# Will this change to a Trainium2 kernel pass its check?

The kernel runs 3 model parts in a row (switch, bloom560, glmedge) on the 8 cores of one Trainium2 chip. It is written with Tile and Bass and kept as a source tree under src/, which a build step joins into one file. The check builds it, runs it in the instruction-level simulator with the race detector on, and compares the outputs with a reference. The source before the change passes.

## The change

~~~diff
--- a/src/bloom560/outproj.py
+++ b/src/bloom560/outproj.py
@@ -20,7 +20,7 @@
     return ticks
 def norm(k, ticks):
     nc, a, pe, v, s, dve, act = k.nc, k.a, k.pe, k.nc.vector, k.nc.scalar, k.dve, k.act
-    warm(k, 3, 5)
+    warm(k, 3, 8)
     for i, (lo, hi) in enumerate(HALVES):
         pe.wait(v, ticks[i])
         last = v.bn_stats(out=a.st2[:, i, :], in_=a.ps[:, lo:hi])
--- a/src/bloom560/sections.py
+++ b/src/bloom560/sections.py
@@ -20,7 +20,7 @@
         k.act.wait(k.nc.scalar, k.act(k.nc.scalar.activation(k.a.y0b[:, 767:768], k.a.zeros[:, 0:1], ACTF.Copy)))
         rest(k, "back")
         load.load_up(k, (2,))
-        warm(k, 4, 4)
+        warm(k, 4, 7)
         ticks = combine.combine(k)
         summed = prepare.bias_sums(k)
         front.norm(k, *ticks)
--- a/src/common/softmax.py
+++ b/src/common/softmax.py
@@ -130,6 +130,7 @@
         self.exp(n - 1)
         self.turn(n - 2)
         self.copy(n - 2)
+        warm(self.k, 1, 2)
         self.turn(n - 1, slice(0, 1))
         self.mix(n - 3)
         self.turn(n - 1, slice(1, 2))
--- a/src/switch/experts.py
+++ b/src/switch/experts.py
@@ -63,17 +63,13 @@
 def expand(k, hid, done):
     nc, a, pe, dve = k.nc, k.a, k.pe, k.dve
     dve.wait(nc.tensor, hid[FT - 1])
-    for (lo, hi), ready, banks in zip(WIDE, (done[:2], done[2:]), ((5, 6), (3, 3))):
+    for (lo, hi), ready, banks in zip(WIDE, (done[:2], done[2:]), ((5, 6), (3, 2))):
         for c, tick in ready:
             c.wait(nc.tensor, tick)
         for h in range(2):
-            out = a.bank(banks[h])[:, (hi - lo) * h * (lo > 0) : (hi - lo) * (h * (lo > 0) + 1)]
+            out = a.bank(banks[h])[:, 0 : hi - lo]
             last = chain(nc, out, ((a.expand[:, s, h, :], a.eo[:, s, lo:hi]) for s in range(2)))
-            if lo == 0:
-                eng, c, copy = (nc.vector, dve, nc.vector.tensor_copy) if h else (nc.scalar, k.act, nc.scalar.copy)
-                pe.wait(eng, pe(last))
-                c(copy(a.back[:, h, lo:hi], out))
-        if lo:
-            pe.wait(nc.scalar, pe(last))
-            k.act(nc.scalar.copy(a.back[:, :, lo:hi], a.bank(3).rearrange("p (h f) -> p h f", h=2)))
+            eng, c, copy = (nc.vector, dve, nc.vector.tensor_copy) if h else (nc.scalar, k.act, nc.scalar.copy)
+            pe.wait(eng, pe(last))
+            c(copy(a.back[:, h, lo:hi], out))
 
--- a/src/switch/sections.py
+++ b/src/switch/sections.py
@@ -135,5 +135,5 @@
         for _ in aside:
             pass
         experts.expand(k, hid, experts.down(k, hid, tail, got_down))
-        warm(k, 2, 12)
+        warm(k, 4, 14)
 
~~~

## Review

The diff changes the arguments of warm in three files, adds a call of it in src/common/softmax.py, and changes a PSUM bank in the second pass of expand. Where is warm defined, and with which bank numbers is it called over src/?

~~~text
$ grep -rnE 'warm\(|def bank|\.bank\(' src
src/bloom560/sections.py:23:        warm(k, 4, 4)
src/bloom560/sections.py:40:        warm(k, 3, 6)
src/bloom560/sections.py:60:        warm(k, 2, 4)
src/bloom560/mlp.py:12:        out = [a.bank(3 + m)[:, 0:128] if first else a.bank(number)[:, 128 * m : 128 * m + 128] for m in range(4)]
src/bloom560/mlp.py:28:    out = a.bank((2, 7)[half]) if side else a.ps[:, lo:hi]
src/bloom560/mlp.py:47:            out, w = a.bank(4 + half)[32 * (m % 4) : 32 * (m % 4) + 32, :], getattr(a, f"wd2_{m // 4}")
src/bloom560/mlp.py:54:    k.dve(k.nc.vector.tensor_tensor((k.a.pp_0, k.a.pp_1)[half][:], k.a.bank((2, 7)[half]), k.a.brow2[:, 1, lo:hi], op=ALU.add), by=2)
src/bloom560/front.py:24:        zt = a.bank(2 + i, dtype=BF)[:, 0:384]
src/bloom560/front.py:30:    warm(k, 4, 12)
src/bloom560/outproj.py:23:    warm(k, 3, 5)
src/bloom560/outproj.py:40:        zt = a.bank(bank, dtype=BF).rearrange("p (i t) -> p i t", t=128)
src/bloom560/prepare.py:38:    columns.turn(k, a.bank(7))
src/bloom560/prepare.py:40:        out = a.bank(5)[:, m : m + 1]
src/bloom560/prepare.py:49:    dve.wait(v, dve(v.tensor_copy(a.cols[:], a.bank(7).bitcast(BF)[:, 0 : columns.NT])))
src/bloom560/prepare.py:51:    dve.wait(v, dve(v.tensor_tensor(a.bias2[:, 0:3], a.bank(5)[:, 0:3], a.cols[:, at : at + 3], op=ALU.add)))
src/bloom560/qkv.py:13:        out = a.bank(self.banks[m])[:, 256 * b : 256 * b + 256].rearrange("p (r j) -> p r j", r=8)
src/bloom560/qkv.py:20:        cols, bank, head_a, head_b = slice(512 * c, 512 * c + 512), a.bank(self.banks[m]), slice(0, 64), slice(64, 128)
src/bloom560/qkv.py:37:        vt = a.bank(self.banks[TURNED], dtype=BF)[:, 0:512]
src/switch/experts.py:9:        outs = {t: a.bank(bank)[:, 256 * (t % 2) : 256 * (t % 2) + SLOTS] for t in tiles}
src/switch/experts.py:28:        out, cols = a.bank((6, 5, 4, 7)[m % 4]), slice(m, None, FT)
src/switch/experts.py:49:        first, second = a.bank(low)[:, 0 : hi - lo], a.bank(high)[:, 0 : hi - lo]
src/switch/experts.py:70:            out = a.bank(banks[h])[:, (hi - lo) * h * (lo > 0) : (hi - lo) * (h * (lo > 0) + 1)]
src/switch/experts.py:78:            k.act(nc.scalar.copy(a.back[:, :, lo:hi], a.bank(3).rearrange("p (h f) -> p h f", h=2)))
src/switch/fallback.py:9:    turned = a.bank(2, dtype=BF)[:, 0:768]
src/switch/fallback.py:16:    nc, a, ins, out = k.nc, k.a, k.ins, k.a.bank(3)
src/switch/sections.py:23:        warm(k, 3, 12)
src/switch/sections.py:38:        sixes = columns.turn_sixes(k, a.bank(1))
src/switch/sections.py:43:        gain = columns.copy_sixes(k, a.bank(1), sixes)
src/switch/sections.py:44:        warm(k, 3, 5)
src/switch/sections.py:111:        warm(k, 6, 2)
src/switch/sections.py:112:        rows = columns.turn_rest(k, a.bank(7)[:, 420:])
src/switch/sections.py:114:        columns.copy_rest(k, a.bank(7)[:, 420:], rows)
src/switch/sections.py:115:        warm(k, 6, 6)
src/switch/sections.py:126:        warm(k, 6, 5)
src/switch/sections.py:138:        warm(k, 2, 12)
src/switch/route.py:17:    nc, a, ps = k.nc, k.a, k.a.bank(7)
src/switch/route.py:23:    nc, a, v, dve, pe, ps = k.nc, k.a, k.nc.vector, k.dve, k.pe, k.a.bank(7)
src/switch/route.py:70:    bank = a.bank(7, dtype=BF)
src/switch/front.py:46:                last = nc.tensor.transpose(a.bank(TURNED[c // 2], dtype=BF)[:, at : at + 128], a.x1all[:, i, c::KT], a.ident[:])
src/switch/front.py:54:            out, in_, g = a.h1t[:, c, 512 * n : 512 * n + 512], a.bank(TURNED[b], dtype=BF)[:, 512 * (c % 2) :][:, 0:512], six(a, "switch_g_a", c)
(71 lines in all)
~~~

The grep was cut at 40 lines; it gave call sites such as warm(k, 4, 4) and warm(k, 2, 12), but not the definition of warm. The diff calls warm from src/common/softmax.py too. What does common/warm.py, the likely home of the name, write, and into which bank?

~~~text
$ cat -n src/common/warm.py | sed -n '1,30p'
1	from src.common.kernel import ACTF
2	def warm(k, bank, n):
3	    out = k.a.bank(bank) if isinstance(bank, int) else bank
4	    for _ in range(n):
5	        k.nc.tensor.matmul(out, k.a.zeros[:, 0:128], k.a.zeros[:], start=True, stop=True)
6	def touch(k, pe="", act="", dve="", bank=7, spare=6):
7	    nc, column = k.nc, k.a.first_column
8	    for name in pe.split():
9	        nc.tensor.matmul(k.a.bank(bank)[0:1, 0:1], column(name), k.a.zeros[:, 0:1], start=True, stop=True)
10	    for names, eng, c, row in ((act, nc.scalar, k.act, 0), (dve, nc.vector, k.dve, 32)):
11	        cells = [column(name) for name in names.split()] + ([] if spare is None else [k.a.bank(spare)[row : row + 1, 0:1]])
12	        for cell in cells:
13	            rows = slice(0, 128) if cell.shape[0] == 128 else slice(row, row + 1)
14	            last = eng.activation(cell, k.a.zeros[rows, 0:1], ACTF.Copy) if eng is nc.scalar else eng.memset(cell, 0.0)
15	        c.wait(eng, c(last))
16	    return k.dve.n
~~~

The diff moves the second half of expand from bank 3 alone to banks 3 and 2. In src/switch/experts.py, which banks and which waits does the code before expand use for down and hidden?

~~~text
$ cat -n src/switch/experts.py | sed -n '1,80p'
1	from src.common.columns import six
2	from src.common.kernel import ACTF, ALU, chain
3	from src.switch.config import FT, KT, SLOTS
4	from src.switch.outproj import WIDE
5	def compaction(k):
6	    nc, a, pe = k.nc, k.a, k.pe
7	    ticks = []
8	    for bank, tiles in ((2, (0, 1)), (3, (2, 3)), (4, (4,)), (7, (5,))):
9	        outs = {t: a.bank(bank)[:, 256 * (t % 2) : 256 * (t % 2) + SLOTS] for t in tiles}
10	        for t in tiles:
11	            last = chain(nc, outs[t], ((a.sent_in[:, h, t::KT], a.compact[:, h, 0:SLOTS]) for h in range(2)))
12	        on_act = bank in (2, 4)
13	        eng, c = (nc.scalar, k.act) if on_act else (nc.vector, k.dve)
14	        pe.wait(eng, pe(last))
15	        for t in tiles:
16	            scale = six(a, "switch_g_m", t)
17	            ins = nc.scalar.activation(a.hc[:, t, :], outs[t], ACTF.Copy, scale=scale) if on_act else nc.vector.tensor_scalar_mul(a.hc[:, t, :], outs[t], scale)
18	            ticks.append((c, c(ins)))
19	    return ticks
20	def gate_up(k, ready, aside):
21	    nc, a, pe, dve, v, s = k.nc, k.a, k.pe, k.dve, k.nc.vector, k.nc.scalar
22	    ticks = []
23	    def arriving():
24	        for t, (c, tick) in enumerate(ready):
25	            c.wait(nc.tensor, tick)
26	            yield a.w_e_gate[:, t, 0::FT], a.hc[:, t, :]
27	    for m in range(FT):
28	        out, cols = a.bank((6, 5, 4, 7)[m % 4]), slice(m, None, FT)
29	        if m >= 4:
30	            dve.wait(nc.tensor, ticks[m - 4])
31	        if m:
32	            chain(nc, out[:, 0:SLOTS], ((a.w_e_gate[:, t, cols], a.hc[:, t, :]) for t in range(KT)))
33	        else:
34	            for t, (w, x) in enumerate(arriving()):
35	                nc.tensor.matmul(out[:, 0:SLOTS], w, x, start=t == 0, stop=t == KT - 1)
36	        tick = pe(chain(nc, out[:, 256 : 256 + SLOTS], ((a.w_e_up[:, t, cols], a.hc[:, t, :]) for t in range(KT))))
37	        pe.wait(s, tick)
38	        if m >= 2:
39	            dve.wait(s, ticks[m - 2])
40	        k.act.wait(v, k.act(s.activation(a.relu1[:, m % 2, :], out[:, 0:SLOTS], ACTF.Relu)))
41	        ticks.append(dve(v.tensor_tensor(a.hid1[:, m, 0:SLOTS], a.relu1[:, m % 2, :], out[:, 256 : 256 + SLOTS], op=ALU.mult)))
42	        next(aside, None)
43	    return ticks
44	def down(k, hid, zeros, got):
45	    nc, a, pe = k.nc, k.a, k.pe
46	    k.pool.wait(nc.tensor, zeros)
47	    done = []
48	    for (lo, hi), low, high in zip(WIDE, (2, 3), (4, 7)):
49	        first, second = a.bank(low)[:, 0 : hi - lo], a.bank(high)[:, 0 : hi - lo]
50	        for m in range(FT):
51	            k.dve.wait(nc.tensor, hid[m])
52	            if lo == 0 and m % 4 == 0:
53	                nc.tensor.wait_ge(*got[m // 4])
54	            last = nc.tensor.matmul(first, a.hid1[:, m, 0:128], a.w_e_down[:, m, lo:hi], start=m == 0, stop=m == FT - 1)
55	        pe.wait(nc.scalar, pe(last))
56	        done.append((k.act, k.act(nc.scalar.copy(a.eo[:, 0, lo:hi], first))))
57	        for m in range(FT):
58	            part = second[64 * (m % 2) : 64 * (m % 2) + 64, :]
59	            last = nc.tensor.matmul(part, a.hid1[:, m, 128:192], a.w_e_down[:, m, lo:hi], start=m < 2, stop=m >= FT - 2)
60	        pe.wait(nc.vector, pe(last))
61	        done.append((k.dve, k.dve(nc.vector.tensor_copy(a.eo[:, 1, lo:hi], second))))
62	    return done
63	def expand(k, hid, done):
64	    nc, a, pe, dve = k.nc, k.a, k.pe, k.dve
65	    dve.wait(nc.tensor, hid[FT - 1])
66	    for (lo, hi), ready, banks in zip(WIDE, (done[:2], done[2:]), ((5, 6), (3, 3))):
67	        for c, tick in ready:
68	            c.wait(nc.tensor, tick)
69	        for h in range(2):
70	            out = a.bank(banks[h])[:, (hi - lo) * h * (lo > 0) : (hi - lo) * (h * (lo > 0) + 1)]
71	            last = chain(nc, out, ((a.expand[:, s, h, :], a.eo[:, s, lo:hi]) for s in range(2)))
72	            if lo == 0:
73	                eng, c, copy = (nc.vector, dve, nc.vector.tensor_copy) if h else (nc.scalar, k.act, nc.scalar.copy)
74	                pe.wait(eng, pe(last))
75	                c(copy(a.back[:, h, lo:hi], out))
76	        if lo:
77	            pe.wait(nc.scalar, pe(last))
78	            k.act(nc.scalar.copy(a.back[:, :, lo:hi], a.bank(3).rearrange("p (h f) -> p h f", h=2)))
~~~

The diff adds warm(self.k, 1, 2) between copy(n - 2) and turn(n - 1). In src/common/softmax.py, which banks hold live scores, transposes or mixed outputs at that point?

~~~text
$ cat -n src/common/softmax.py | sed -n '1,80p'
1	from src.common.arena import BF
2	from src.common.kernel import ACTF, ALU
3	from src.common.warm import warm
4	COLUMNS = (slice(0, 65), slice(65, 130))
5	def spread(half, i, n, turned):
6	    if n == 4:
7	        return [(half.rearrange("p s (b j) -> p b s j", b=2), turned.rearrange("p (b s j) -> p b s j", b=2, s=8))]
8	    pairs, at = [], 0
9	    while n:
10	        m, b, s = 2 - i % 2 if n > 1 else 1, i // 2, 4 * (i % 2)
11	        pairs.append((half[:, s : s + 4 * m, 32 * b : 32 * b + 32], turned[:, at : at + 128 * m].rearrange("p (s j) -> p s j", j=32)))
12	        i, n, at = i + m, n - m, at + 128 * m
13	    return pairs
14	class Units:
15	    key = values = s = p = pt = nat = negm = rec = back = None
16	    units = on_dve = ()
17	    fill = ()
18	    def __init__(self, k):
19	        self.k, self.t, self.last = k, {}, len(self.units) - 1
20	    def wait(self, engine, *key):
21	        counter, tick = self.t[key]
22	        counter.wait(engine, tick)
23	    def place(self, u):
24	        return self.units[u][1] % 4
25	    def mixed(self, u):
26	        return (6 + u // 4 % 2 if u < self.last else 7 - u // 4 % 2), self.place(u)
27	    def halves(self, u):
28	        n = self.units[u][2] // 128
29	        mid = (n + 1) // 2 if u == self.last else n
30	        return [(i, lo, hi, bank) for i, lo, hi, bank in ((0, 0, mid, 4 + u % 2), (1, mid, n, 0)) if lo < hi]
31	    def score(self, u):
32	        k, nc, (head, tile, n) = self.k, self.k.nc, self.units[u]
33	        if u >= 2:
34	            self.wait(nc.tensor, "max", u - 2)
35	        out = k.a.bank(2 * (u % 2), 2)
36	        if u in self.fill:
37	            warm(k, 2 * (u % 2), 1)
38	        for x in range(0, n, 512):
39	            last = nc.tensor.matmul(out[:, x : min(n, x + 512)], self.q(head, tile), self.key[:, x : min(n, x + 512)], start=True, stop=True)
40	        self.t["score", u] = k.pe, k.pe(last)
41	    def maximum(self, u):
42	        k, v, (head, tile, n) = self.k, self.k.nc.vector, self.units[u]
43	        self.wait(v, "score", u)
44	        if u >= 2:
45	            self.wait(v, "exp", u - 2, 0)
46	        self.t["max", u] = k.dve, k.dve(v.tensor_tensor_reduce(
47	            out=self.s[:, u % 2, 0:n], in0=k.a.bank(2 * (u % 2), 2)[:, 0:n], in1=self.bias(head, tile, n), scale=-1.0, scalar=3.0e38,
48	            op0=ALU.add, op1=ALU.min, accum_out=self.negm[:, u : u + 1],
49	        ))
50	    def exp(self, u):
51	        k, s = self.k, self.k.nc.scalar
52	        self.wait(s, "max", u)
53	        if u >= 2:
54	            self.wait(s, "turn", u - 2, 0)
55	        for i, lo, hi, _ in self.halves(u):
56	            x = slice(128 * lo, 128 * hi)
57	            self.t["exp", u, i] = k.act, k.act(s.activation(self.p[:, u % 2, x], self.s[:, u % 2, x], ACTF.Exp, bias=self.negm[:, u : u + 1], scale=-1.0))
58	    def turn(self, u, only=slice(None)):
59	        k, nc = self.k, self.k.nc
60	        for i, lo, hi, bank in self.halves(u)[only]:
61	            self.wait(nc.tensor, "exp", u, i)
62	            if u >= 2:
63	                self.wait(nc.tensor, *(("max", u - 1) if i else ("copy", u - 2, 0)))
64	            for j in range(lo, hi):
65	                last = nc.tensor.transpose(k.a.bank(bank, dtype=BF)[:, 128 * (j - lo) : 128 * (j - lo) + 128], self.weights(self.p[:, u % 2, :], j), k.a.ident[:])
66	            self.t["turn", u, i] = k.pe, k.pe(last)
67	    def copy(self, u):
68	        k, nc = self.k, self.k.nc
69	        on_dve = u in self.on_dve or u == self.last
70	        eng, c, copy = (nc.vector, k.dve, nc.vector.tensor_copy) if on_dve else (nc.scalar, k.act, nc.scalar.copy)
71	        for i, lo, hi, bank in self.halves(u):
72	            self.wait(eng, "turn", u, i)
73	            if u >= 2 and not i:
74	                self.wait(eng, "mix", u - 2)
75	            self.t["copy", u, i] = c, c(copy(self.pt[:, u % 2, 128 * lo : 128 * hi], k.a.bank(bank, dtype=BF)[:, 0 : 128 * (hi - lo)]))
76	    def mix(self, u):
77	        k, nc, (bank, place), taken = self.k, self.k.nc, self.mixed(u), COLUMNS[self.units[u][0]]
78	        if u % 4 == 0 and u >= 8:
79	            self.wait(nc.tensor, "sent", u - 8)
80	        if u == self.last:
~~~

The first grep listed warm(k, 2, 12) at src/switch/sections.py:138 after expand. Which matmuls and which banks stand before and after expand in this file, so that bank 2 and bank 4 can be judged?

~~~text
$ cat -n src/switch/sections.py | sed -n '80,140p'
80	        second_k = qkv.project(k, qkv.K, 1, x)
81	        k.pool.wait(nc.tensor, got_w[qkv.V])
82	        qkv.project_v(k, 0, x, range(2))
83	        k.pool.wait(nc.vector, first)
84	        own = qkv.own(k, 0, queries)
85	        keys.append(qkv.keys(k, 1, second_k, on_act=True))
86	        for ticket in got_b:
87	            nc.vector.wait_ge(*ticket)
88	        attention.Attention(k, x, ones, {0: [*keys, (k.dve, own)]}, late).run()
89	def dispatch(k):
90	    a = k.a
91	    with section(
92	        k, "switch_dispatch",
93	        pe="ps ident selg compact xo got1a got1b wo1 sel h1 zeros below mown owner mine ones split blocks nrowb six eight sloperow",
94	        act="ps zeros junk_s rr h1",
95	        dve="ps gown mown rank sel pos16 selg gall mall sums mine owner split nrow nrowb cnt row16 val compact count comb expand h1 rr colv ba2 bx2",
96	    ):
97	        rest(k, "mix1b")
98	        bloom_load.load_qkv(k)
99	        masked = route.masks(k)
100	        outproj.begin(k)
101	        touch(k, pe="wo1", act="sent", dve="h1", bank=6, spare=5)
102	        counted = route.count(k, masked)
103	        outproj.project_own(k, 0)
104	        route.sender(k, counted)
105	        outproj.project_own(k, 1)
106	        route.gated(k)
107	        ready = route.receiver(k)
108	        outproj.select(k, outproj.project_shared(k))
109	        finished(k, k.act, "sent")
110	        finished(k, k.dve, "sent")
111	        warm(k, 6, 2)
112	        rows = columns.turn_rest(k, a.bank(7)[:, 420:])
113	        route.turn(k, ready)
114	        columns.copy_rest(k, a.bank(7)[:, 420:], rows)
115	        warm(k, 6, 6)
116	def expert(k):
117	    nc, a = k.nc, k.a
118	    with section(
119	        k, "switch_experts",
120	        pe="ps sent_in compact hc w_e_gate w_e_up hid1 w_e_down expand eo zeros",
121	        act="ps zeros colv hc relu1 eo back wraw2 wqkv2",
122	        dve="ps colv cnt ncmax flag hc relu1 hid1 eo back alibi2 wqkv2 wext2",
123	        pool="hid1 alibi2",
124	    ):
125	        touch(k, pe="compact", act="hc relu1", dve="hid1", spare=5)
126	        warm(k, 6, 5)
127	        tail = k.pool(nc.gpsimd.memset(a.hid1[:, :, experts.SLOTS :], 0.0))
128	        rest(k, "sent")
129	        got_down = load.load_expert(k, "down")
130	        bloom_load.load_out_projection(k)
131	        bloom_load.load_up(k, (0, 1))
132	        ready = experts.compaction(k)
133	        aside = chain(prepare.alongside(k), route.overflow(k))
134	        hid = experts.gate_up(k, ready, aside)
135	        for _ in aside:
136	            pass
137	        experts.expand(k, hid, experts.down(k, hid, tail, got_down))
138	        warm(k, 2, 12)
~~~

warm writes a full bank with no wait; even units score within banks 0 and 1, odd ones within 2 and 3, and maximum reads them. Hazard A: warm on bank 1 before maximum of an even last unit ends. Hazard B: banks 2, 3 and 4 around expand. Hazard C: the copies into the second range of back are now split over two counters. What order does run in src/common/softmax.py give?

~~~text
$ cat -n src/common/softmax.py | sed -n '80,150p'
80	        if u == self.last:
81	            self.wait(nc.tensor, "sent", u - 7)
82	        out, v, n = k.a.bank(bank)[:, 128 * place : 128 * place + 65], self.values[:].rearrange("p j h e -> p j (h e)"), self.units[u][2] // 128
83	        for i, lo, hi, _ in self.halves(u):
84	            self.wait(nc.tensor, "copy", u, i)
85	            for j in range(lo, hi):
86	                last = nc.tensor.matmul(out, self.pt[:, u % 2, 128 * j : 128 * j + 128], v[:, j, taken], start=j == 0, stop=j == n - 1)
87	        self.t["mix", u] = k.pe, k.pe(last)
88	    def places(self, first, n):
89	        lo = min(self.mixed(u)[1] for u in range(first, first + n))
90	        return slice(lo, lo + n)
91	    def normalize(self, first, n):
92	        k, v, at = self.k, self.k.nc.vector, self.places(first, n)
93	        out = k.a.bank(self.mixed(first)[0]).rearrange("p (u e) -> p u e", u=4)[:, at, :]
94	        self.wait(v, "mix", first + n - 1)
95	        k.dve.wait(v, k.dve(v.reciprocal(self.rec[:, at], out[:, :, 64])))
96	        self.t["nat", first] = k.dve, k.dve(v.tensor_tensor(self.nat[:, at, :], out[:, :, 0:64], self.rec[:, at].unsqueeze(2).broadcast_to([128, n, 64]), op=ALU.mult))
97	    def send(self, first, n, on_act=False):
98	        k, nc, at, head = self.k, self.k.nc, self.places(first, n), self.units[first][0]
99	        self.wait(nc.tensor, "nat", first)
100	        turned = k.a.bank(self.mixed(first)[0], dtype=BF)[0:64, 0:512]
101	        for u in range(at.start, at.stop):
102	            last = nc.tensor.transpose(turned[:, 128 * u : 128 * u + 128], self.nat[:, u, :], self.back[:])
103	        eng, c = (nc.scalar, k.act) if on_act else (nc.vector, k.dve)
104	        k.pe.wait(eng, k.pe(last))
105	        for out, in_ in self.sent(first // 4, at.start, n, turned[:, 128 * at.start : 128 * at.stop], on_act):
106	            last = self.deliver(eng, head, out, in_, on_act)
107	        self.t["sent", first] = c, c(last)
108	    def deliver(self, eng, head, out, in_, on_act):
109	        return eng.copy(out, in_) if on_act else eng.tensor_copy(out, in_)
110	    def run(self, beside):
111	        n = self.last + 1
112	        for step in range(n):
113	            at = lambda place: beside[step, place]() if (step, place) in beside else None
114	            self.score(step)
115	            self.maximum(step)
116	            if step >= 1:
117	                self.exp(step - 1)
118	            at("score")
119	            if step >= 2:
120	                self.turn(step - 2)
121	                self.copy(step - 2)
122	            at("turn")
123	            if step >= 3:
124	                self.mix(step - 3)
125	            at("mix")
126	            if step % 4 == 2 and step >= 6:
127	                self.normalize(step - 6, 4)
128	            if step % 4 == 3 and step >= 7:
129	                self.send(step - 7, 4, on_act=step == n - 1)
130	        self.exp(n - 1)
131	        self.turn(n - 2)
132	        self.copy(n - 2)
133	        self.turn(n - 1, slice(0, 1))
134	        self.mix(n - 3)
135	        self.turn(n - 1, slice(1, 2))
136	        self.copy(n - 1)
137	        warm(self.k, 1, 1)
138	        self.mix(n - 2)
139	        self.normalize(n - 4, 3)
140	        self.mix(n - 1)
141	        self.send(n - 4, 3, on_act=True)
142	        self.normalize(n - 1, 1)
143	        self.send(n - 1, 1)
144	        warm(self.k, 1, 5)
~~~

The expand change makes the vector engine write half 1 of the second range of back, where the scalar engine wrote both halves of that range. Who reads a.back and with which wait, what units do the attention classes have, where is zeros set, and how does section order engines?

~~~text
$ grep -rnE 'a\.back|\bunits\b|\bWIDE\b|HALVES =|def section|def finished|def rest|zeros = |zeros\[:\]|"zeros"|Units\)|class Attention|fallback\.|\bback = ' src
src/bloom560/outproj.py:6:HALVES = ((0, 512), (512, 1024))
src/bloom560/attention.py:3:class Attention(Units):
src/bloom560/attention.py:5:    units = [(h, i, 128 * i + 128) for h, tiles in order for i in tiles]
src/bloom560/attention.py:12:        self.s, self.p, self.pt, self.nat, self.negm, self.rec, self.back = a.s2, a.p2, a.pt2, a.nat2, a.negm2, a.rec2, a.ident
src/switch/experts.py:4:from src.switch.outproj import WIDE
src/switch/experts.py:48:    for (lo, hi), low, high in zip(WIDE, (2, 3), (4, 7)):
src/switch/experts.py:66:    for (lo, hi), ready, banks in zip(WIDE, (done[:2], done[2:]), ((5, 6), (3, 3))):
src/switch/experts.py:75:                c(copy(a.back[:, h, lo:hi], out))
src/switch/experts.py:78:            k.act(nc.scalar.copy(a.back[:, :, lo:hi], a.bank(3).rearrange("p (h f) -> p h f", h=2)))
src/switch/fallback.py:6:from src.switch.outproj import WIDE
src/switch/fallback.py:26:    for lo, hi in WIDE:
src/switch/fallback.py:35:        for lo, hi in WIDE:
src/switch/outproj.py:6:WIDE = ((0, 512), (512, 768))
src/switch/outproj.py:8:    for lo, hi in WIDE:
src/switch/outproj.py:11:    lo, hi = WIDE[i]
src/switch/outproj.py:17:    for lo, hi in WIDE:
src/switch/outproj.py:26:    for i, (lo, hi) in enumerate(WIDE):
src/switch/outproj.py:41:    for lo, hi in WIDE[::-1]:
src/switch/attention.py:4:class Attention(Units):
src/switch/attention.py:5:    units = [(0, i, 1024) for i in range(8)] + [(1, i, 1024) for i in range(4)]
src/switch/attention.py:12:        self.s, self.p, self.pt, self.nat, self.negm, self.rec, self.back = a.s1, a.p1, a.pt1, a.nat1, a.negm1, a.rec1, a.flip
src/switch/combine.py:1:from src.switch.outproj import WIDE
src/switch/combine.py:5:    for lo, hi in WIDE:
src/switch/combine.py:7:            last = nc.tensor.matmul(a.ps[:, lo:hi], a.comb[:, h, :], a.back_in[:, h, lo:hi], start=False, stop=h == 1, skip_group_check=True)
src/schedule.py:19:        exchange(k, [(a.back_in[:], a.back[:])], rearrange=ROWS, sizes=dict(j=16))
src/common/warm.py:5:        k.nc.tensor.matmul(out, k.a.zeros[:, 0:128], k.a.zeros[:], start=True, stop=True)
src/common/stream.py:28:def rest(k, name):
src/common/order.py:16:def finished(k, counter, *names, before=0):
src/common/order.py:19:def section(k, name, **uses):
src/common/constants.py:14:    ("zeros", [512], BF),
src/common/constants.py:24:    g.memset(a.zeros[:], 0.0)
src/common/exchange.py:24:            peer, back = (get_cc_xor_peer_info(x, 1, node_id_4=arm.node_id_4) for x in (arm.logical, arm.logical ^ 1))
src/common/softmax.py:15:    key = values = s = p = pt = nat = negm = rec = back = None
src/common/softmax.py:16:    units = on_dve = ()
src/common/softmax.py:19:        self.k, self.t, self.last = k, {}, len(self.units) - 1
src/common/softmax.py:24:        return self.units[u][1] % 4
src/common/softmax.py:28:        n = self.units[u][2] // 128
src/common/softmax.py:32:        k, nc, (head, tile, n) = self.k, self.k.nc, self.units[u]
src/common/softmax.py:42:        k, v, (head, tile, n) = self.k, self.k.nc.vector, self.units[u]
src/common/softmax.py:77:        k, nc, (bank, place), taken = self.k, self.k.nc, self.mixed(u), COLUMNS[self.units[u][0]]
(42 lines in all)
~~~

run in src/common/softmax.py places the new warm after turn(n-2); src/switch/attention.py:5 gives 12 units, so the last is 11, on banks 2 and 3. The bloom list needs its order. The grep found section in src/common/order.py:19. By what are the users of one name ordered between sections?

~~~text
$ cat -n src/common/order.py | sed -n '1,60p'
1	from contextlib import contextmanager
2	class Counter:
3	    def __init__(self, tc, name, engine):
4	        self.sem, self.engine, self.n = tc.alloc_semaphore(name), engine, 0
5	        self.seen = {}
6	    def __call__(self, ins, by=1):
7	        ins.then_inc(self.sem, by)
8	        self.n += by
9	        return self.n
10	    def wait(self, engine, tick):
11	        if tick > self.seen.get(engine, 0):
12	            engine.wait_ge(self.sem, tick)
13	            self.seen[engine] = tick
14	    def reset(self):
15	        self.n, self.seen = 0, {}
16	def finished(k, counter, *names, before=0):
17	    k.early.setdefault((counter.sem, counter.n - before), []).extend(getattr(k.a, x)[:] for x in names)
18	@contextmanager
19	def section(k, name, **uses):
20	    counters = dict(pe=k.pe, act=k.act, dve=k.dve, pool=k.pool)
21	    for c in counters.values():
22	        c.reset()
23	    k.stream.reset()
24	    k.early, done = {}, {}
25	    with k.tc.tile_critical(name=name, done=done):
26	        yield
27	        for which, names in uses.items():
28	            c = counters[which]
29	            assert c.n, (name, which)
30	            done.setdefault((c.sem, c.n), []).extend(getattr(k.a, x)[:] for x in names.split())
31	        for key, tensors in (*k.early.items(), *k.stream.done.items()):
32	            done.setdefault(key, []).extend(tensors)
~~~

The grep found the other Units class at src/bloom560/attention.py:3, with units built from order. Is the number of units even, so that the last one scores outside bank 1, and what do its beside entries put near the new warm?

~~~text
$ cat -n src/bloom560/attention.py | sed -n '1,45p'
1	from src.bloom560.qkv import K, Q, TURNED, V, Projection
2	from src.common.softmax import Units, spread
3	class Attention(Units):
4	    order = [(0, range(0, 4)), (1, range(0, 4)), (0, range(4, 8)), (1, range(7, 3, -1))]
5	    units = [(h, i, 128 * i + 128) for h, tiles in order for i in tiles]
6	    on_dve = (1, 3, 5, 7, 9, 13)
7	    fill = range(10, 16)
8	    def __init__(self, k, projections):
9	        super().__init__(k)
10	        a, self.projections = k.a, projections
11	        self.key, self.values = a.k2, a.v2
12	        self.s, self.p, self.pt, self.nat, self.negm, self.rec, self.back = a.s2, a.p2, a.pt2, a.nat2, a.negm2, a.rec2, a.ident
13	    def wait_for(self, c, *what):
14	        for m in what:
15	            for counter, tick in self.projections[c].ticks[m]:
16	                counter.wait(self.k.nc.tensor, tick)
17	    def score(self, u):
18	        if u % 8 == 0:
19	            self.wait_for(u // 8, Q, K)
20	        if u == 9:
21	            self.wait_for(1, TURNED)
22	        super().score(u)
23	    def turn(self, u, *only):
24	        if u == 1:
25	            self.wait_for(0, V)
26	        super().turn(u, *only)
27	    def mix(self, u):
28	        if u % 8 == 0:
29	            self.wait_for(u // 8, TURNED)
30	        super().mix(u)
31	    def q(self, head, tile):
32	        return (self.k.a.qb2 if head else self.k.a.qa2)[:, 128 * tile : 128 * tile + 128]
33	    def bias(self, head, tile, n):
34	        return self.k.a.alibi2[:, head, 1024 - n : 1024]
35	    def weights(self, p, j):
36	        return p[:, 128 * j : 128 * j + 128]
37	    def sent(self, g, i, n, turned, on_act):
38	        return spread(self.k.a.mix2[64 * (g % 2) : 64 * (g % 2) + 64, :, 64 * (g // 2) : 64 * (g // 2) + 64], i, n, turned)
39	def attention(k):
40	    one, two = Projection(k, 0, (1, 0, 5, 7)), Projection(k, 1, (1, 3, 3, 3))
41	    for m in (K, Q, V):
42	        one.project(m, 0)
43	    for m in (K, Q, V):
44	        one.project(m, 1)
45	        one.take(m)
~~~

The grep showed the send of a.back at src/schedule.py:19. Since expand now finishes on both engines, what waits stand between expert and that exchange, and which section follows it on bank 2, 3 or 4?

~~~text
$ cat -n src/schedule.py | sed -n '1,50p'
1	from concourse import mybir
2	from src.bloom560 import sections as bloom
3	from src.common.exchange import Blocks, Rows, exchange, on_rank0, relay
4	from src.glmedge import mlp as glm_mlp
5	from src.glmedge import sections as glm
6	from src.switch import sections as switch
7	from src.switch.fallback import fallback, read_flag
8	HEADS, ROWS = "R p S t -> S p R t", "R (S j) a f -> S (R j) a f"
9	def run(k):
10	    a = k.a
11	    y0, y1 = Rows(k, [a.y0b], k.outs[0]), Rows(k, [a.y1b_0, a.y1b_1], k.outs[1])
12	    y2 = Blocks(k, glm_mlp.pieces(k), a.y2all, k.outs[2])
13	    with k.tc.manual_schedule():
14	        switch.attend(k)
15	        exchange(k, [(a.got1a[0:64], a.mix1a[0:64]), (a.got1b[64:128], a.mix1b[64:128])], rearrange=HEADS)
16	        switch.dispatch(k)
17	        exchange(k, [(a.sent_in[:], a.sent[:])], rearrange=ROWS, sizes=dict(j=16))
18	        switch.expert(k)
19	        exchange(k, [(a.back_in[:], a.back[:])], rearrange=ROWS, sizes=dict(j=16))
20	        fallback(k, read_flag(k))
21	        bloom.begin(k)
22	        quarters = enumerate((a.zall2_0, a.zall2_1, a.zall2_2, a.zall2_3))
23	        exchange(k, [(out[:].rearrange("p r k t -> p r (k t)"), a.z2t[:, b, :, :].rearrange("p k t -> p (k t)")) for b, out in quarters], repeat="R p f -> S p R f")
24	        bloom.attend(k)
25	        y0.own()
26	        exchange(k, [(a.got2[:], a.mix2[:])], rearrange=HEADS)
27	        bloom.project(k)
28	        outs = [a.h3p[:], a.prq3[0:32, :], a.pr_0[:], a.x4n[:], a.pr_1[:]]
29	        with relay(k, outs, [y0.moves()]) as to:
30	            to.swap([(a.h3p[:], a.h3t[:])])
31	            to.move(y0.moves())
32	            bloom.neighbour(k)
33	            to.swap([(a.prq3[0:32, :], a.pq3[32:64, :])])
34	            to.swap([(a.pr_0[:], a.pp_0[:])])
35	            bloom.rows(k)
36	            to.send(a.x4n[:], a.z4[1:32:2, :], repeat="R j f -> S (R j) f")
37	            to.settle()
38	            to.swap([(a.pr_1[:], a.pp_1[:])])
39	        bloom.feed(k)
40	        on_rank0(k, y0.store)
41	        parts = [(getattr(a, f"parts3_{n}")[:], getattr(a, f"part3_{n}")[:]) for n in range(len(glm_mlp.PIECES))]
42	        with relay(k, [out for out, _ in parts], [y1.moves(0), y1.moves(1), y2.moves()]) as to:
43	            to.move(y1.moves(0))
44	            on_rank0(k, lambda: y1.store(0))
45	            glm.feed(k)
46	            to.move(y1.moves(1))
47	            on_rank0(k, lambda: (y1.store(1), y1.own()))
48	            for part in parts:
49	                to.send(*part, rearrange="R (S j) f -> S (R j) f", sizes=dict(j=16))
50	            glm.finish(k)
~~~

Order: done takes the final act and dve counts for back and ps, so hazard C is covered; bloom has 16 units, the last being 15, which closes A there. Hazard D: warm at a section's end carries no tick. What comes next on banks 2 and 4 in bloom's begin, and what surrounds warm(k, 4, 4), reached from the diff and src/schedule.py:21?

~~~text
$ cat -n src/bloom560/sections.py | sed -n '1,62p'
1	from src.bloom560 import attention, front, load, mlp, outproj, prepare
2	from src.bloom560.config import FT
3	from src.common.kernel import ACTF
4	from src.common.norm import LN_EXP
5	from src.common.order import finished, section
6	from src.common.stream import rest
7	from src.common.warm import touch, warm
8	from src.glmedge import front as glm_front
9	from src.glmedge import load as glm_load
10	from src.glmedge import mlp as glm_mlp
11	from src.switch import combine
12	def begin(k):
13	    with section(
14	        k, "bloom_norm",
15	        pe="ps comb back_in ident z2 zeros vrows vquads wraw2 ba2 wext2 bx2",
16	        act="ps zeros y0b mv2 z2t",
17	        dve="ps y0b st2 mv2 z2 cols bias2",
18	    ):
19	        touch(k, pe="comb", act="z2t", dve="y0b z2")
20	        k.act.wait(k.nc.scalar, k.act(k.nc.scalar.activation(k.a.y0b[:, 767:768], k.a.zeros[:, 0:1], ACTF.Copy)))
21	        rest(k, "back")
22	        load.load_up(k, (2,))
23	        warm(k, 4, 4)
24	        ticks = combine.combine(k)
25	        summed = prepare.bias_sums(k)
26	        front.norm(k, *ticks)
27	        finished(k, k.dve, "z2t")
28	        prepare.biases(k, summed)
29	def attend(k):
30	    with section(
31	        k, "bloom_attention",
32	        pe="ps ident wqkv2 zall2_0 zall2_1 zall2_2 zall2_3 vt2 qa2 qb2 k2 p2 pt2 v2 nat2 zeros",
33	        act="ps zeros bias2 qa2 vt2 v2 s2 negm2 p2 pt2 mix2",
34	        dve="ps bias2 qa2 qb2 k2 v2 alibi2 negm2 s2 pt2 rec2 nat2 mix2",
35	        pool="pick3 sum3",
36	    ):
37	        glm_front.constants(k)
38	        touch(k, pe="wqkv2", act="qa2 vt2 v2 p2", dve="k2 qb2 s2 mix2")
39	        prepare.pad(k)
40	        warm(k, 3, 6)
41	        rest(k, "z2t")
42	        load.load_up(k, (3,))
43	        load.load_row_biases(k)
44	        load.load_down(k, range(4))
45	        glm_load.load_gate(k, range(EARLIER))
46	        attention.attention(k)
47	EARLIER = 1
48	def project(k):
49	    nc = k.nc
50	    with section(
51	        k, "bloom_outproj",
52	        pe="ps zeros ones brow2 ident y0b got2 wo2 z3 hid2 wu2_0 wu2_1 wu2_2 wu2_3 wd2_0 wd2_1",
53	        act="ps zeros mv2 shift2 z3 colv hid2 cols",
54	        dve="ps st2 mv2 shift2 z3 colv x3r brow2",
55	    ):
56	        touch(k, pe="wo2 wu2_0 wu2_1 wu2_2 wu2_3 wd2_0 wd2_1", act="hid2", dve="z3 h3t x3r")
57	        rest(k, "mix2")
58	        glm_load.load_gate(k, range(EARLIER, 8))
59	        outproj.begin(k)
60	        warm(k, 2, 4)
61	        ticks = outproj.project(k)
62	        ready = outproj.norm(k, ticks)
~~~

Hazard D needs the spare cells that other engines write in PSUM through touch, read at src/common/warm.py:11-14. Which touch calls name bank 4 or 2, which classes derive from Units, what does fallback do on bank 2 with which ordering, and which banks do the ticketless side pieces and outproj halves use?

~~~text
$ grep -rnE 'touch\(|Units\)|tile_critical|class Units|run\(\{|a\.bank\(2|bank\(3\)|turned\b.*ident|banks? in |_banks|bank_|\(HALVES, |tc\.If' src
src/bloom560/sections.py:19:        touch(k, pe="comb", act="z2t", dve="y0b z2")
src/bloom560/sections.py:38:        touch(k, pe="wqkv2", act="qa2 vt2 v2 p2", dve="k2 qb2 s2 mix2")
src/bloom560/sections.py:56:        touch(k, pe="wo2 wu2_0 wu2_1 wu2_2 wu2_3 wd2_0 wd2_1", act="hid2", dve="z3 h3t x3r")
src/bloom560/front.py:24:        zt = a.bank(2 + i, dtype=BF)[:, 0:384]
src/bloom560/attention.py:3:class Attention(Units):
src/bloom560/attention.py:46:    Attention(k, (one, two)).run({
src/switch/experts.py:12:        on_act = bank in (2, 4)
src/switch/experts.py:66:    for (lo, hi), ready, banks in zip(WIDE, (done[:2], done[2:]), ((5, 6), (3, 3))):
src/switch/experts.py:78:            k.act(nc.scalar.copy(a.back[:, :, lo:hi], a.bank(3).rearrange("p (h f) -> p h f", h=2)))
src/switch/fallback.py:9:    turned = a.bank(2, dtype=BF)[:, 0:768]
src/switch/fallback.py:11:        nc.tensor.transpose(turned[:, 128 * t : 128 * t + 128], a.h1[:, t::KT], a.ident[:])
src/switch/fallback.py:16:    nc, a, ins, out = k.nc, k.a, k.ins, k.a.bank(3)
src/switch/fallback.py:41:    with k.tc.If(flag != 0, preferred_fallthrough_block=False):
src/switch/sections.py:101:        touch(k, pe="wo1", act="sent", dve="h1", bank=6, spare=5)
src/switch/sections.py:125:        touch(k, pe="compact", act="hc relu1", dve="hid1", spare=5)
src/switch/attention.py:4:class Attention(Units):
src/switch/attention.py:52:        super().run({
src/switch/qkv.py:28:    nc, out, in_ = k.nc, tiles(k.a.k1[:, 512 * n : 512 * n + 512]), natural(k.a.bank(2 + n))
src/common/warm.py:6:def touch(k, pe="", act="", dve="", bank=7, spare=6):
src/common/order.py:25:    with k.tc.tile_critical(name=name, done=done):
src/common/softmax.py:14:class Units:
src/common/softmax.py:30:        return [(i, lo, hi, bank) for i, lo, hi, bank in ((0, 0, mid, 4 + u % 2), (1, mid, n, 0)) if lo < hi]
src/common/softmax.py:35:        out = k.a.bank(2 * (u % 2), 2)
src/common/softmax.py:47:            out=self.s[:, u % 2, 0:n], in0=k.a.bank(2 * (u % 2), 2)[:, 0:n], in1=self.bias(head, tile, n), scale=-1.0, scalar=3.0e38,
src/common/softmax.py:60:        for i, lo, hi, bank in self.halves(u)[only]:
src/common/softmax.py:71:        for i, lo, hi, bank in self.halves(u):
src/glmedge/sections.py:13:        touch(k, act="y2_1 y2_3", dve="y2_0 y2_2 y2_4", spare=None)
src/glmedge/sections.py:24:        touch(k, spare=6)
src/glmedge/mlp.py:26:    for half, bank in enumerate((5, 6)):
src/glmedge/front.py:45:    touch(k, act="gate3 r3", dve="y1r z4", spare=None)
~~~

No touch call names bank 4 or bank 2: the calls in src/switch and src/bloom560 take spare 5 or the default 6, so hazard D finds no write of touch in bank 4. Only two classes derive from Units. The code of combine, fallback, and bloom outproj was seen in part. Does the check on the changed kernel agree?

## Verdict

1. The change lengthens warm runs, adds warm(self.k, 1, 2) in src/common/softmax.py, moves expand's last product from bank 3 to bank 2 and splits its copy over the scalar and vector engines.
2. Bank 1 in run: even units score there (softmax.py:35). Both classes end on an odd unit: switch has 12 units, bloom 16. The last therefore scores in banks 2 and 3. For unit n-2, turn waits for exp (line 61), and exp waits for max (line 52), the reader of bank 1. Turns use banks 4, 5 and 0, mixes 6 and 7. Closed.
3. Bank 2 in expand: down's product there is read by the scalar copy in done[0] (experts.py:56), which expand awaits through done[:2] before its first pass. WIDE's second range is 256 columns, so both halves of back are written in full. Closed.
4. Bank 4 under warm(k, 4, 14): its reader is the vector copy in done[1] (line 61), awaited too. Closed.
5. Readers of back: the section lists back and ps for act and dve, and order.py:30 takes each final count, after the new copies. Closed.
6. The last warm has no tick, but in switch and bloom touch writes PSUM on the scalar and vector engines in spare 5 or 6 and by matmul in bank 6 or 7, not in bank 4. Closed for touch; the rest of fallback was not read, so it is weighed as likely safe.
7. The longer runs on banks 3 and 4 in bloom keep their place and bank. Their earlier readers were not all read; a fault is unlikely. The weightiest risk, step 2, comes out safe.

Forecast: passes.

## The check

~~~text
tile_stack_switch_bloom560_glmedge.py: 40 modules, 1953 lines
Relative error of output 0 in the simulator: 4.141e-03
Relative error of output 1 in the simulator: 6.899e-03
Relative error of output 2 in the simulator: 7.873e-03
1 passed
~~~

## What the pass rests on

The run answered the question: the changed kernel passes, with relative errors from 4.141e-03 to 7.873e-03. The new warm in src/common/softmax.py carries no wait, and units end on an odd number. Does the safety of that warm rest on its bank, that is, does bank 3, where the last unit scores, fail?

Bank 1 is the choice that makes the new warm in src/common/softmax.py safe. Unit n-1 is odd, so its scores lie in banks 2 and 3 and its maximum on the vector engine reads them. Just before the new warm, turn(n-2) makes the tensor engine wait for exp of unit n-2 and copy of unit n-4. No wait seen there covers maximum of unit n-1. With bank 3, the zero products overwrite scores that the vector engine may still be reading, and nothing orders the write with that read.

~~~diff
--- a/src/common/softmax.py
+++ b/src/common/softmax.py
@@ -130,7 +130,7 @@
         self.exp(n - 1)
         self.turn(n - 2)
         self.copy(n - 2)
-        warm(self.k, 1, 2)
+        warm(self.k, 3, 2)
         self.turn(n - 1, slice(0, 1))
         self.mix(n - 3)
         self.turn(n - 1, slice(1, 2))
~~~

The build succeeds, and Worker 1 raises PsumBankConflict in the switch attention section, between the tensor engine's matmul write to PSUM bank 3 and the vector engine's tensor_tensor_reduce read of the last unit's scores.

~~~text
tile_stack_switch_bloom560_glmedge.py: 40 modules, 1953 lines
E   concourse.bass_interp.WorkerRaceCondition: Worker process crashed during simulation: 1 (exit code 1), 2 (exit code 1), 3 (exit code 1), 4 (exit code 1), 5 (exit code 1), 6 (exit code 1), 7 (exit code 1), 8 (exit code 1)
E   Worker 1 raised bass_rust.PsumBankConflict: PSUM bank conflict (core 0): PE WRITE(ps) and the earlier DVE READ(ps) both use PSUM bank 3, partitions 0-31, and nothing orders them: the earlier instruction is DVE instruction #62 and engine PE is only synchronized with DVE instructions through #61. Two engines may not access one 2048-byte PSUM bank within the same 32-partition quadrant at the same time, reads included and whether or not their bytes overlap (here partitions 0-127 on DVE and 0-127 on PE): the bank is one single-ported RAM per partition and the hardware does not arbitrate. On trn2 the NEFF runs to completion and NRT reports TRAINIUM_NC_ERROR_TYPE_PSUM_COLLISION (NRT_EXEC_COMPLETED_WITH_ERR, code 1004), a colliding read can return corrupted data and a colliding Activation or DVE write is mostly dropped; measured for every pairing of a PE write, an Activation read or write and a DVE read or write in one block, clean across quadrants and across banks. Order the two with a semaphore wait, or put them on different banks. (neuron-cc's scheduler fences such pairs, in a pass co
E   Prior Instruction I-942 : DVE TENSOR_TENSOR_REDUCE_ADD_MIN wait:S[act]>=36 out=[dt.float32@timed_kernel/s1_119_set+1024:[[2048, 128], [1, 1024]], dt.float32@timed_kernel/negm1_148_set+11:[[12, 128], [1, 1]]] in=[dt.float32@ps_set+1024:[[4096, 128], [1, 1024]], dt.bfloat16@timed_kernel/bias_b_116_set:[[1408, 128], [1, 1024]], 300000000000000000000000000000000000000, -1] isa_opcode=174 verify=True op_name=TENSOR_TENSOR_REDUCE_ADD_MIN rd1_en=True subdim=0 shape=CustomDveShape.TTSS imm2=0.0 row=2 perf_max=0 stateful=False  layer=timed_kernel
E   Current Instruction I-986 :  PE Matmult out=[dt.float32@ps_set+1536:[[4096, 128], [1, 512]]] in=[dt.bfloat16@timed_kernel/zeros_104_set:[[512, 128], [1, 512]], dt.bfloat16@timed_kernel/zeros_104_set:[[512, 128], [1, 128]]] start_tensor_calc=True stop_tensor_calc=True tile_size=(128, 128) tile_position=(0, 0)  layer=timed_kernel
E   Prior READ AP: PhysicalAccessPattern(ap=[[4096, 128], [1, 1024]], offset=1024, dtype=dt.float32, dynamic_ap_info=None, memref='ps', memsetref='ps_set', shape_register=None, bass_ap=None)
E   Current WRITE AP: PhysicalAccessPattern(ap=[[4096, 128], [1, 512]], offset=1536, dtype=dt.float32, dynamic_ap_info=None, memref='ps', memsetref='ps_set', shape_register=None, bass_ap=None)
E   Prior Instruction Traceback:
E     File "test_sim_stack_switch_bloom560_glmedge.py", line 1161, in test_tile_stack_switch_bloom560_glmedge
E       _rtest()
E     File "test_sim_stack_switch_bloom560_glmedge.py", line 867, in test_tile_stack_switch_bloom560_glmedge
E       _ret = tile_stack_switch_bloom560_glmedge_kernel(tc, ins, outs)
E     File "src/main.py:32, in tile_stack_switch_bloom560_glmedge_kernel
E       schedule__run(k)
E     File "src/schedule.py:14, in schedule__run
E       switch_sections__attend(k)
E     File "src/switch/sections.py:88, in switch_sections__attend
E       switch_attention__Attention(k, x, ones, {0: [*keys, (k.dve, own)]}, late).run()
E     File "src/switch/attention.py:52, in run
E       super().run({
E     File "src/common/softmax.py:115, in run
E       self.maximum(step)
E     File "src/common/softmax.py:46, in maximum
E       self.t["max", u] = k.dve, k.dve(v.tensor_tensor_reduce(
E     File "concourse/bass.py", line 1006, in tensor_tensor_reduce
E     File "concourse/bass.py", line 1227, in custom_op
E   Current Instruction Traceback:
E     File "test_sim_stack_switch_bloom560_glmedge.py", line 1161, in test_tile_stack_switch_bloom560_glmedge
E       _rtest()
E     File "test_sim_stack_switch_bloom560_glmedge.py", line 867, in test_tile_stack_switch_bloom560_glmedge
E       _ret = tile_stack_switch_bloom560_glmedge_kernel(tc, ins, outs)
E     File "src/main.py:32, in tile_stack_switch_bloom560_glmedge_kernel
E       schedule__run(k)
E     File "src/schedule.py:14, in schedule__run
E       switch_sections__attend(k)
E     File "src/switch/sections.py:88, in switch_sections__attend
E       switch_attention__Attention(k, x, ones, {0: [*keys, (k.dve, own)]}, late).run()
E     File "src/switch/attention.py:52, in run
E       super().run({
...
E       common_warm__warm(self.k, 3, 2)
E     File "src/common/warm.py:5, in common_warm__warm
E       k.nc.tensor.matmul(out, k.a.zeros[:, 0:128], k.a.zeros[:], start=True, stop=True)
E   (The other workers' errors are in this exception's `raised`, and on stderr.)
1 failed
~~~

## Why

In src/common/softmax.py, the added warm(self.k, 1, 2) writes bank 1 of ps without a wait of its own. The scores of unit n-2 there are covered: turn(n-2) waits for exp, which waits for the vector engine's maximum. Unit n-1 is odd in both classes and scores in banks 2 and 3. With bank 3 instead, the run failed in switch attention: the tensor engine was synchronized with vector instructions through #61, and the reader was #62. Worker 1 raised PsumBankConflict, reported inside a WorkerRaceCondition. The runs do not isolate the expand change or the longer warms.

At the end of run, warm writes on bank 1 held, while one on bank 3, with nothing ordering it after the last unit's maximum, failed.

Read before the verdict: src/common/warm.py:1-30, src/switch/experts.py:1-80, src/common/softmax.py:1-80, src/switch/sections.py:80-140, src/common/softmax.py:80-150, src/common/order.py:1-60, src/bloom560/attention.py:1-45, src/schedule.py:1-50, src/bloom560/sections.py:1-62.
